# Will this change to a Trainium2 kernel pass its check?

The kernel runs 3 model parts in a row (ditxl, bertb, codegen350) on the 8 cores of one Trainium2 chip. It is written with Tile and Bass and kept as a source tree under src/, which a build step joins into one file. The check builds it, runs it in the instruction-level simulator with the race detector on, and compares the outputs with a reference. The source before the change passes.

## The change

~~~diff
--- a/src/bertb/ff.py
+++ b/src/bertb/ff.py
@@ -51,8 +51,6 @@
         dve.tensor_tensor(t.b_r[:, f, :], out, t.b_x1b[:, f, :], ALU.add).then_inc(s.bd_dve, 1)
 def ln(k):
     t, s = k.t, k.s
-    k.pe.wait_ge(s.ck_act, 6)
-    k.pe.wait_ge(s.ck_dve, 6)
     m = Norm(t.b_r[:], t.b_rb[:], t.b_c[:], t.b_sq[:], t.b_rstd[:], t.b_t[:], t.eps5[:], c.D, STATS, (s.bd_pe, s.bd_dve, s.bd_act), {"pe": 2, "dve": 1, "act": 0})
     norm(k, m, 2, t.b_y[:], t.b_cols[:, c.G_M : c.G_M + 6], t.b_cols[:, c.B_M : c.B_M + 6])
 
--- a/src/bertb/heads.py
+++ b/src/bertb/heads.py
@@ -3,7 +3,7 @@
 from src.bertb import qkv
 from src.ditxl.config import NT as N
 BASE = dict(pe=4 * N + 2, max=2 * N, row=2, exp=2 * N, pv=2, mix=4)
-def run(k):
+def run(k, before, fill):
     t, s, pe = k.t, k.s, k.pe
     a = attn.Heads(c.NT, c.E, c.AUG, c.SCALE, qkv.BANKS, (6, 7), (t.b_qT0, t.b_qT1), (t.b_kT0, t.b_kT1), t.b_vA, t.b_pT, t.b_nmax, t.b_rec, t.b_mix, BASE)
     pe.wait_ge(s.bq_act, 2)
@@ -13,6 +13,7 @@
             qkv.turn_v(k)
             pe.wait_ge(s.bq_act, 4)
         attn.s_tile(k, a, 0, i), attn.maximum(k, a, 0, i)
+    before()
     pe.wait_ge(s.up_act, 10)
-    attn.second_half(k, a)
+    attn.second_half(k, a, fill)
 
--- a/src/bertb/oproj.py
+++ b/src/bertb/oproj.py
@@ -16,7 +16,6 @@
     t, s, pe, dve = k.t, k.s, k.pe, k.dve
     ps = k.bank(TURN, dt=BF)[:, : c.KC * c.L].rearrange("p (f l) -> p f l", l=c.L)
     pe.wait_ge(s.x_bmix, exchange.RECV)
-    pe.wait_ge(s.ro_act, 2)
     for f in range(c.KC):
         last = pe.transpose(ps[:, f, :], t.b_mr[:, f, :], t.ident[: c.L, : c.L])
     last.then_inc(s.bo_pe, 1)
--- a/src/codegen350/keys.py
+++ b/src/codegen350/keys.py
@@ -8,23 +8,28 @@
 def key_t(k, b):
     v, i = tile(k, b)
     return v[:, i, :, :].rearrange("p h e -> p (h e)")
-def turn(k, g, bank):
-    s, pe, engine = k.s, k.pe, (k.act, k.dve)[g % 2]
-    first = c.GROUP * g
+ORDER = (6, 7, 8, 9, 10, 11, 0, 1, 2, 3, 4, 5)
+BANKS = (0, 6, 7)
+def turn(k, r):
+    s, pe, engine = k.s, k.pe, (k.act, k.dve)[r % 2]
+    first = c.GROUP * ORDER[r]
     v, i = tile(k, first)
     if i == 0:
         n = c.KEYS[first // c.PIECE]
         pe.wait_ge(k.ring[n % RING], 16 * (n // RING + 1))
-    if g >= 3:
-        pe.wait_ge((s.ck_act, s.ck_dve)[(g - 3) % 2], (g - 3) // 2 + 1)
-    ps = k.bank(bank, dt=BF)
+    if r >= 3:
+        pe.wait_ge((s.ck_act, s.ck_dve)[(r - 3) % 2], (r - 3) // 2 + 1)
+    ps = k.bank(BANKS[r % 3], dt=BF)
     for b in range(c.GROUP):
         last = pe.transpose(ps[:, 128 * b : 128 * b + 128], v[:, i + b, :, :].rearrange("p h e -> p (h e)"), k.t.ident[:])
     last.then_inc(s.ck_pe, 1)
-    engine.wait_ge(s.ck_pe, g + 1)
+    engine.wait_ge(s.ck_pe, r + 1)
     out, src = v[:, i : i + c.GROUP, :, :].rearrange("p b h e -> p b (h e)"), ps.rearrange("p (b n) -> p b n", n=128)
     if engine is k.act:
         engine.copy(out, src).then_inc(s.ck_act, 1)
     else:
         engine.tensor_copy(out, src).then_inc(s.ck_dve, 1)
+def turned(k, engine, n):
+    engine.wait_ge(k.s.ck_act, n // 2)
+    engine.wait_ge(k.s.ck_dve, n // 2)
 
--- a/src/codegen350/qkv.py
+++ b/src/codegen350/qkv.py
@@ -3,7 +3,6 @@
 from src.common.norm_t import Norm, affine, center, mean_pe, scaled, variance
 from src.common.stream import RING
 from src.codegen350 import config as c
-from src.codegen350.rot import ROT
 BANKS = {"q": 0, "k": 4, "v": 5, "qr": 1, "kr": 2}
 STATS = (6, 7)
 def hand_over(k):
@@ -39,8 +38,6 @@
         dve.wait_ge(s.cq_pe, i + 1)
         dve.tensor_copy(out[:], k.bank(BANKS[n])[:, : c.B]).then_inc(s.cq_dve, 1)
         pe.wait_ge(s.cq_dve, 2 + i)
-        if i == 0:
-            pe.wait_ge(s.cr_dve, ROT)
         pe.matmul(k.bank(BANKS[n + "r"])[:, : c.B], t.c_rot[:], out[:], start=True, stop=True).then_inc(s.cq_pe, 1)
     act.wait_ge(s.cq_pe, 3)
     act.copy(t.c_v[:], k.bank(BANKS["v"])[:, : c.B]).then_inc(s.cq_act, 1)
--- a/src/common/attn.py
+++ b/src/common/attn.py
@@ -82,15 +82,18 @@
     dve.reciprocal(a.rec[:], o[:, :, a.e : a.e + 1]).then_inc(s.at_mix, 1)
     dve.wait_ge(s.at_mix, a.b["mix"] + 2 * h + 1)
     dve.tensor_mul(a.mix[:, :, a.e * h : a.e * h + a.e], o[:, :, : a.e], a.rec[:].to_broadcast([128, n, a.e])).then_inc(s.at_mix, 1)
-def second_half(k, a):
-    n = a.n
+def second_half(k, a, fill=()):
+    n, fill = a.n, iter(fill)
+    more = lambda: next(fill, lambda: None)()
     row(k, a, 0)
     empty_row(k, a, 0, k.act)
     for i in range(n):
         s_tile(k, a, 1, i)
         maximum(k, a, 1, i)
+        more()
         t_tile(k, a, 0, i)
         exp(k, a, 0, i)
+        more()
         if i:
             pv(k, a, 0, i - 1)
     row(k, a, 1)
@@ -100,6 +103,7 @@
     for i in range(n):
         t_tile(k, a, 1, i)
         exp(k, a, 1, i)
+        more()
         if i:
             pv(k, a, 1, i - 1)
     pv(k, a, 1, n - 1)
--- a/src/common/kernel.py
+++ b/src/common/kernel.py
@@ -5,13 +5,13 @@
 BF, F32 = mybir.dt.bfloat16, mybir.dt.float32
 ALU, ACT, AX = mybir.AluOpType, mybir.ActivationFunctionType, mybir.AxisListType
 class Kernel:
-    def __init__(self, tc, ins, outs, sems, plan, slab, psum):
+    def __init__(self, tc, ins, outs, sems, plan, psum):
         nc = tc.nc
         self.tc, self.nc, self.ins, self.outs = tc, nc, ins, outs
         self.pe, self.act, self.dve, self.pool, self.sp = nc.tensor, nc.scalar, nc.vector, nc.gpsimd, nc.sync
         self.s = SimpleNamespace(**{n: tc.alloc_semaphore(n) for n in sems})
         self.t = place_all(nc, plan)
-        self.slab, self.psum = slab, psum
+        self.psum = psum
         self.ring = [getattr(self.s, n) for n in STREAM]
     def bank(self, b, n=1, dt=F32):
         v = self.psum[:, b * BANK : (b + n) * BANK]
--- a/src/common/sems.py
+++ b/src/common/sems.py
@@ -11,5 +11,5 @@
 CODEGEN350 = (
     "rows_c cr_pe cr_dve ck_pe ck_act ck_dve x_hand_c cl_pe cl_dve cl_act cq_pe cq_dve cq_act cs_pe cs_dve cs_act cf_pe cf_act cf_dve x_part x_out"
 ).split()
-NAMES = ["su_pool", "su_dve", "sent", "sent_ff", "sent0", "own0", "at_pe", "at_max", "at_row", "at_exp", "at_pv", "at_mix", *DITXL, *BERTB, *CODEGEN350, *STREAM]
+NAMES = ["su_pool", "su_dve", "end", "sent", "sent_ff", "sent0", "own0", "at_pe", "at_max", "at_row", "at_exp", "at_pv", "at_mix", *DITXL, *BERTB, *CODEGEN350, *STREAM]
 
--- a/src/ditxl/ln1.py
+++ b/src/ditxl/ln1.py
@@ -13,20 +13,20 @@
 def turn(k, j):
     t, s, pe = k.t, k.s, k.pe
     pe.wait_ge(s.ln_nm, j + 1)
-    if j >= 3:
-        pe.wait_ge(s.ln_ev, j - 2)
-        pe.wait_ge(s.ln_evd, j - 2)
-    slot, xh = k.bank(2 * (j % 3), 2, BF), t.d_xh[:, j % 3, :].rearrange("n (p f) -> n p f", f=c.KC)
+    if j >= 2:
+        pe.wait_ge(s.ln_ev, j - 1)
+        pe.wait_ge(s.ln_evd, j - 1)
+    slot, xh = k.bank(3 * (j % 2), 3), t.d_xh[:, j % 3, :].rearrange("n (p f) -> n p f", f=c.KC)
     for f in range(c.KC):
-        at = 128 * f if f < 5 else 1024 + 128 * (f - 5)
-        last = pe.transpose(slot[:, at : at + 128], xh[:, :, f], t.ident[:])
+        last = pe.matmul(slot[:, 128 * f : 128 * f + 128], xh[:, :, f], t.ident[:], start=True, stop=True)
     last.then_inc(s.ln_tp, 1)
 def empty(k, j):
     t, s, act, dve = k.t, k.s, k.act, k.dve
-    slot = k.bank(2 * (j % 3), 2, BF)
+    slot = k.bank(3 * (j % 2), 3)[:, : 128 * c.KC].rearrange("p (f n) -> p f n", n=128)
     out = t.d_xT[:, :, 128 * j : 128 * j + 128]
     act.wait_ge(s.ln_tp, j + 1)
-    act.copy(out[:, 0:5, :], slot[:, 0:640].rearrange("p (f n) -> p f n", n=128)).then_inc(s.ln_ev, 1)
+    act.copy(out[:, 0:4, :], slot[:, 0:4, :])
+    act.copy(out[:, 8, :], slot[:, 8, :]).then_inc(s.ln_ev, 1)
     dve.wait_ge(s.ln_tp, j + 1)
-    dve.tensor_copy(out[:, 5:9, :], slot[:, 1024:1536].rearrange("p (f n) -> p f n", n=128)).then_inc(s.ln_evd, 1)
+    dve.tensor_copy(out[:, 4:8, :], slot[:, 4:8, :]).then_inc(s.ln_evd, 1)
 
--- a/src/main.py
+++ b/src/main.py
@@ -1,7 +1,7 @@
 from concourse import mybir
 from src.common.kernel import Kernel
 from src.common.sems import NAMES
-from src.plan import PLAN, SLAB
+from src.plan import PLAN
 from src.schedule import program
 ALL = ("core_a", "core_b", "hbm")
 def input_shard_spec():
@@ -22,7 +22,7 @@
     return spec
 def tile_stack_ditxl_bertb_codegen350_kernel(tc, ins, outs):
     nc = tc.nc
-    with nc.sbuf_tensor("slab", [128, SLAB // 2], mybir.dt.bfloat16) as slab, nc.psum_tensor("banks", [128, 4096], mybir.dt.float32) as psum:
-        k = Kernel(tc, ins, outs, NAMES, PLAN, slab, psum)
+    with nc.psum_tensor("banks", [128, 4096], mybir.dt.float32) as psum:
+        k = Kernel(tc, ins, outs, NAMES, PLAN, psum)
         program(k)
 
--- a/src/plan.py
+++ b/src/plan.py
@@ -32,9 +32,10 @@
 K3, end = c.key(k3_at, 3, "oproj")
 PLAN = CONST + D_COLS + B_COLS + C_CONSTS + EARLY + D_FF + B_FF + C_VALUES + C_WEIGHTS + MIDDLE + B_OVER_WO + B_OVER_FF
 PLAN += C_WO + ROWS + B_ACTS + B_FIRST + C_ACTS + K0 + K1 + K2 + K3
-SLAB = END - BASE
-FREE = SLAB - end
+FREE = END - BASE - end
 assert values_end <= b_ff_at and k0_end <= MIDDLE_AT and weights_end <= k0_at and over_wo_end <= ff_at and wo_end <= ROWS_AT
 assert c_acts_end <= k2_at and acts_end <= FIRST_AT, (c_acts_end - k2_at, acts_end - FIRST_AT)
 assert FREE >= 0, FREE
+BEFORE = ("c_row", "c_cs", "c_one", "c_csc", "c_swap")
+LAST = {n for n, *_ in C_CONSTS + C_VALUES + C_WEIGHTS + C_WO + C_ACTS + K0 + K1 + K2 + K3 if n not in BEFORE} | {"ident", "ones", "eps5", "b_cols"}
 
--- a/src/schedule.py
+++ b/src/schedule.py
@@ -8,9 +8,10 @@
 from src.codegen350 import keys, rot, scores
 from src.codegen350 import load as cload
 from src.codegen350 import qkv as cqkv
+from src import stream_order as stream
+from src.plan import LAST
 from src.common import exchange, setup
 from src.ditxl import columns, down, heads, ln1, load, mod, oproj, out, own, qkv, stats, up
-from src.stream_order import stream
 BF = mybir.dt.bfloat16
 def start(k):
     k.act.preload_act_table_set("exp_and_others")
@@ -53,32 +54,41 @@
     down.total(k, 0, 1), bqkv.hand_over(k, 1)
     up.up(k, 1, 0)
     down.total(k, 0, 2)
+    up.up(k, 1, 1)
 def bertb(k):
     bqkv.fixed(k)
     boproj.residual(k)
     bqkv.products(k), bqkv.empty(k)
-    up.up(k, 1, 1), up.up(k, 1, 2)
-    bheads.run(k)
+    bheads.run(k, lambda: up.up(k, 1, 2), [lambda m=m: down.down(k, 1, m, m + 1) for m in range(9)])
     boproj.send_mix(k, 8)
+    k.pe.wait_ge(k.s.at_mix, 8)
+    for r in range(4):
+        keys.turn(k, r)
     rot.ranks(k), rot.masks(k)
-    down.down(k, 1, 0, 9)
-    out.rows(k, 0)
+    keys.turned(k, k.pe, 4)
     boproj.project(k), boproj.ln(k)
     down.residual(k, 1)
     for p in range(3):
         down.total(k, 1, p)
-    out.rows(k, 1)
+    out.rows(k, 0), out.rows(k, 1)
     ff.up(k), ff.residual(k)
-    rot.rotation(k, 0)
-    k.pe.wait_ge(k.s.cr_dve, 22)
-    for g in range(keys.GROUPS):
-        keys.turn(k, g, (0, 6, 7)[g % 3])
-    ff.down(k), ff.ln(k)
+    for r in range(4, 8):
+        keys.turn(k, r)
+    ff.down(k)
+    keys.turned(k, k.pe, 8)
+    ff.ln(k)
     cqkv.hand_over(k)
     bout.rows(k)
+    rot.rotation(k, 1)
+    k.pe.wait_ge(k.s.br_act, 1)
+    k.pe.wait_ge(k.s.bd_act, 5)
+    for r in range(8, 12):
+        keys.turn(k, r)
 def codegen350(k):
     cqkv.zero(k)
+    keys.turned(k, k.pe, 12)
     cqkv.ln(k)
+    k.pe.wait_ge(k.s.cr_dve, rot.ROT)
     cqkv.products(k)
     scores.scores(k), scores.maximum(k)
     cff.up(k)
@@ -87,21 +97,26 @@
     scores.values(k)
     cff.share(k), cff.finish(k)
 def program(k):
-    tc, nc = k.tc, k.nc
+    tc, nc, s, t = k.tc, k.nc, k.s, k.t
     k.y0, k.y1 = nc.dram_tensor("y0_rows", [768, 1152], BF), nc.dram_tensor("y1_rows", [384, 768], BF)
-    with tc.tile_critical(name="layers"):
-        stream(k)
+    def store(*pairs):
+        for arm in tc.SwitchCoreId([mybir.EngineType.SP], n=128):
+            if arm.logical % 8 == 0:
+                for out, src in pairs:
+                    nc.sync.dma_start(out, src)
+    with tc.tile_critical(name="ditxl_bertb"):
+        stream.before_codegen(k)
         start(k)
         ditxl(k)
         bertb(k)
+        exchange.wait_rank0(k, k.sp, [s.x_y0_0, s.x_y0_1], 2)
+    store((k.outs[0][:, :], k.y0[:, :]))
+    with tc.tile_critical(name="codegen350", done={(s.end, 1): [v[:] for n, v in vars(t).items() if n in LAST] + [k.psum[:]]}):
+        stream.in_codegen(k)
         codegen350(k)
-        k.dve.wait_ge(k.s.x_out, exchange.RECV)
-        k.pool.wait_ge(k.s.sent, 17 * exchange.SENT)
-        k.pool.wait_ge(k.s.sent_ff, 6 * exchange.SENT)
-        exchange.wait_rank0(k, k.sp, [k.s.x_y0_0, k.s.x_y0_1, k.s.x_y1_0], 3)
-    for arm in tc.SwitchCoreId([mybir.EngineType.SP], n=128):
-        if arm.logical % 8 == 0:
-            nc.sync.dma_start(k.outs[0][:, :], k.y0[:, :])
-            nc.sync.dma_start(k.outs[1][:, :], k.y1[:, :])
-            nc.sync.dma_start(k.outs[2].rearrange("t (r f) -> t r f", r=8), k.t.c_y[:])
+        exchange.wait_rank0(k, k.sp, [s.x_y1_0], 3)
+        k.pool.wait_ge(s.x_out, exchange.RECV)
+        k.pool.wait_ge(s.sent, 17 * exchange.SENT)
+        k.pool.memset(t.c_nm[:], 0.0).then_inc(s.end, 1)
+    store((k.outs[1][:, :], k.y1[:, :]), (k.outs[2].rearrange("t (r f) -> t r f", r=8), t.c_y[:]))
 
--- a/src/stream_order.py
+++ b/src/stream_order.py
@@ -2,7 +2,7 @@
 from src.codegen350 import load as g
 from src.common.exchange import RECV
 from src.ditxl import load as d
-def stream(k):
+def before_codegen(k):
     s, wait = k.s, k.sp.wait_ge
     d.first(k)
     d.second(k)
@@ -25,6 +25,8 @@
     wait(s.sent_ff, 96)
     g.qkv(k)
     g.values(k, 0), g.values(k, 1)
+def in_codegen(k):
+    s, wait = k.s, k.sp.wait_ge
     wait(s.x_hand_c, RECV)
     g.values(k, 2), g.values(k, 3)
     wait(s.bu_pe, 3)
~~~

## Review

The change touches the schedule, the order of key turns, the bank layout of ln1, waits in ff.py, oproj.py and qkv.py, and the split of the critical section. What order do the phases in src/schedule.py have before the change?

~~~text
$ cat -n src/schedule.py | sed -n '1,80p'
1	from concourse import mybir
2	from src.bertb import ff, qkv as bqkv
3	from src.bertb import heads as bheads
4	from src.bertb import load as bload
5	from src.bertb import oproj as boproj
6	from src.bertb import out as bout
7	from src.codegen350 import ff as cff
8	from src.codegen350 import keys, rot, scores
9	from src.codegen350 import load as cload
10	from src.codegen350 import qkv as cqkv
11	from src.common import exchange, setup
12	from src.ditxl import columns, down, heads, ln1, load, mod, oproj, out, own, qkv, stats, up
13	from src.stream_order import stream
14	BF = mybir.dt.bfloat16
15	def start(k):
16	    k.act.preload_act_table_set("exp_and_others")
17	    setup.constants(k)
18	    qkv.fixed(k)
19	    load.rows(k)
20	    bload.rows(k)
21	    cload.rows(k)
22	    stats.own(k, 6)
23	    mod.silu(k, 7)
24	    k.act.preload_act_table_set("natural_log_exp_and_others")
25	    mod.first(k, 7)
26	    columns.columns(k, 4)
27	    columns.second_biases(k)
28	    stats.columns(k, 6)
29	    for j in range(7):
30	        if j < 6:
31	            ln1.scale(k, j), ln1.turn(k, j)
32	        if j:
33	            ln1.empty(k, j - 1)
34	        if j == 2:
35	            mod.first_total(k, 7)
36	    mod.apply_first(k)
37	def ditxl(k):
38	    heads.run(k)
39	    mod.second_total(k, 0)
40	    oproj.send_mix(k)
41	    own.own_rows(k, 2)
42	    bqkv.columns(k, 6)
43	    for u in range(2):
44	        oproj.project(k, u)
45	        oproj.ln2(k, u)
46	        oproj.send_h2(k, u)
47	    for p in range(3):
48	        up.up(k, 0, p)
49	    down.residual(k, 0)
50	    down.down(k, 0, 0, 7)
51	    down.total(k, 0, 0), bqkv.hand_over(k, 0)
52	    down.down(k, 0, 7, 9)
53	    down.total(k, 0, 1), bqkv.hand_over(k, 1)
54	    up.up(k, 1, 0)
55	    down.total(k, 0, 2)
56	def bertb(k):
57	    bqkv.fixed(k)
58	    boproj.residual(k)
59	    bqkv.products(k), bqkv.empty(k)
60	    up.up(k, 1, 1), up.up(k, 1, 2)
61	    bheads.run(k)
62	    boproj.send_mix(k, 8)
63	    rot.ranks(k), rot.masks(k)
64	    down.down(k, 1, 0, 9)
65	    out.rows(k, 0)
66	    boproj.project(k), boproj.ln(k)
67	    down.residual(k, 1)
68	    for p in range(3):
69	        down.total(k, 1, p)
70	    out.rows(k, 1)
71	    ff.up(k), ff.residual(k)
72	    rot.rotation(k, 0)
73	    k.pe.wait_ge(k.s.cr_dve, 22)
74	    for g in range(keys.GROUPS):
75	        keys.turn(k, g, (0, 6, 7)[g % 3])
76	    ff.down(k), ff.ln(k)
77	    cqkv.hand_over(k)
78	    bout.rows(k)
79	def codegen350(k):
80	    cqkv.zero(k)
~~~

The order was shown up to line 80: keys were turned after rot.rotation and before ff.down. The changed code spreads the key turns and interleaves down.down with head attention. Hazards: lost waits, bank sharing of down.down with attention. The interleaving hazard needs the unit 1 banks. On which banks and counts does src/ditxl/down.py run?

~~~text
$ cat -n src/ditxl/down.py | sed -n '1,70p'
1	from src.common import exchange
2	from src.common.kernel import ALU
3	from src.common.stream import RING
4	from src.ditxl import config as c
5	BANKS = ((0, 4, 5), (1, 2, 3))
6	SUM_BANKS = ((0, 4, 5), (1, 2, 3))
7	def down(k, u, first, last_chunk):
8	    t, s, pe, dve = k.t, k.s, k.pe, k.dve
9	    if first == 0:
10	        if u == 0:
11	            for i in (c.WDN, c.WDN + 1):
12	                pe.wait_ge(k.ring[i % RING], 16 * (i // RING + 1))
13	            pe.wait_ge(s.op_act, 12)
14	        else:
15	            pe.wait_ge(s.up_act, 10)
16	            dve.wait_ge(s.sent_ff, 3 * exchange.SENT)
17	    for m in range(first, last_chunk):
18	        if m >= 3:
19	            pe.wait_ge(s.dn_dve, 9 * u + m - 2)
20	        ps = k.bank(BANKS[u][m % 3])[:, :384]
21	        for j, n in enumerate(c.CHUNKS):
22	            if m == 0:
23	                pe.wait_ge(s.up_act, 5 * u + j + 1)
24	            mm = pe.matmul(ps, t.d_wdn[:n, j, 128 * m : 128 * m + 128], t.d_hid[:n, j, :], start=j == 0, stop=j == 4)
25	        mm.then_inc(s.dn_pe, 1)
26	        dve.wait_ge(s.dn_pe, 9 * u + m + 1)
27	        dve.tensor_copy(t.d_part[:, :, m, :], ps.rearrange("p (s l) -> p s l", s=8)).then_inc(s.dn_dve, 1)
28	        if m % 3 == 2:
29	            p = m // 3
30	            k.pool.wait_ge(s.dn_dve, 9 * u + m + 1)
31	            f = slice(m - 2, m + 1)
32	            exchange.scatter(k, t.d_pr[:, u, :, f, :], t.d_part[:, :, f, :], getattr(s, f"x_ff_{u}{p}"), "R p S m l -> S p R m l", s.sent_ff)
33	def residual(k, u):
34	    t, dve = k.t, k.dve
35	    dve.tensor_tensor(t.d_r[:, u], t.d_r[:, u], t.d_mbd[:].unsqueeze(2).to_broadcast([128, c.KC, c.L]), ALU.add).then_inc(k.s.rd_dve, 1)
36	def total(k, u, p):
37	    t, s, pe, dve = k.t, k.s, k.pe, k.dve
38	    ps = k.bank(SUM_BANKS[u][p])[:, : 3 * c.L]
39	    f = slice(3 * p, 3 * p + 3)
40	    pe.wait_ge(getattr(s, f"x_ff_{u}{p}"), exchange.RECV)
41	    pe.wait_ge(s.dn_dve, 9 * u + 7 + p)
42	    for r in range(8):
43	        mm = pe.matmul(ps, t.ident[:], t.d_pr[:, u, r, f, :], start=r == 0, stop=r == 7)
44	    mm.then_inc(s.rd_pe, 1)
45	    dve.wait_ge(s.rd_pe, 3 * u + p + 1)
46	    if p == 0:
47	        dve.wait_ge(s.rd_dve, 10 * u + 1)
48	    for m in range(3):
49	        j = 3 * p + m
50	        dve.scalar_tensor_tensor(t.d_y[:, u, j, :], ps[:, c.L * m : c.L * m + c.L], t.d_mod[:, 3, j : j + 1], t.d_r[:, u, j, :], ALU.mult, ALU.add).then_inc(s.rd_dve, 1)
~~~

The last piece of the unit 1 up projection, up.up(k, 1, 2), moves into the gap before attention's second half. On which banks and counts does src/ditxl/up.py run?

~~~text
$ cat -n src/ditxl/up.py | sed -n '1,40p'
1	from src.common import exchange
2	from src.common.kernel import ACT
3	from src.common.stream import RING
4	from src.ditxl import config as c
5	BANKS = (1, 2, 3, 6, 7)
6	def up(k, u, p):
7	    t, s, pe, act = k.t, k.s, k.pe, k.act
8	    if p == 0 and u == 0:
9	        pe.wait_ge(k.ring[c.WUP % RING], 16 * (c.WUP // RING + 1))
10	    elif p == 0:
11	        pe.wait_ge(s.up_act, 5)
12	    pe.wait_ge(getattr(s, f"x_h2_{u}{p}"), exchange.RECV)
13	    for m, n in enumerate(c.CHUNKS):
14	        for j in range(3 * p, 3 * p + 3):
15	            last = pe.matmul(k.bank(BANKS[m])[:n, :384], t.d_wup[:, j, 128 * m : 128 * m + n], t.d_h2a[:, u, :, j, :], start=j == 0, stop=j == c.KC - 1)
16	        if p == c.PIECES - 1:
17	            last.then_inc(s.up_pe, 1)
18	    if p < c.PIECES - 1:
19	        return
20	    if u == 1:
21	        act.wait_ge(s.dn_pe, 9)
22	    for m, n in enumerate(c.CHUNKS):
23	        act.wait_ge(s.up_pe, 5 * u + m + 1)
24	        act.activation(t.d_hid[:n, m, :], k.bank(BANKS[m])[:n, :384], ACT.Gelu_apprx_tanh, bias=t.d_cols[:n, c.B_UP + m : c.B_UP + m + 1]).then_inc(s.up_act, 1)
~~~

The base counts of the attention heads decide which increments can meet. What does src/bertb/heads.py pass and wait on?

~~~text
$ cat -n src/bertb/heads.py | sed -n '1,30p'
1	from src.common import attn
2	from src.bertb import config as c
3	from src.bertb import qkv
4	from src.ditxl.config import NT as N
5	BASE = dict(pe=4 * N + 2, max=2 * N, row=2, exp=2 * N, pv=2, mix=4)
6	def run(k):
7	    t, s, pe = k.t, k.s, k.pe
8	    a = attn.Heads(c.NT, c.E, c.AUG, c.SCALE, qkv.BANKS, (6, 7), (t.b_qT0, t.b_qT1), (t.b_kT0, t.b_kT1), t.b_vA, t.b_pT, t.b_nmax, t.b_rec, t.b_mix, BASE)
9	    pe.wait_ge(s.bq_act, 2)
10	    pe.wait_ge(s.bq_dve, 2)
11	    for i in range(c.NT):
12	        if i == 2:
13	            qkv.turn_v(k)
14	            pe.wait_ge(s.bq_act, 4)
15	        attn.s_tile(k, a, 0, i), attn.maximum(k, a, 0, i)
16	    pe.wait_ge(s.up_act, 10)
17	    attn.second_half(k, a)
~~~

The lines showed down.py on banks 1, 2, 3 for unit 1 and up.py on 1, 2, 3, 6, 7, with heads.py waiting up_act 10 before second_half. Which banks does src/bertb/qkv.py give attention, and with what waits?

~~~text
$ cat -n src/bertb/qkv.py | sed -n '1,80p'
1	from src.common import exchange
2	from src.common.kernel import ACT, ALU, BF
3	from src.common.stream import RING
4	from src.bertb import config as c
5	from src.bertb.load import ROW_DMAS
6	BANKS = (0, 4, 5)
7	def columns(k, bank):
8	    t, s, pe = k.t, k.s, k.pe
9	    pe.wait_ge(s.rows_b, 16 * ROW_DMAS)
10	    for i in (c.BROWS, c.BROWS + 1):
11	        pe.wait_ge(k.ring[i % RING], 16 * (i // RING + 1))
12	    ps = k.bank(bank, dt=BF)[:, : c.ROWS]
13	    pe.transpose(ps, t.b_rows[:], t.ident[: c.ROWS, : c.ROWS]).then_inc(s.bc_pe, 1)
14	    k.dve.wait_ge(s.bc_pe, 1)
15	    k.dve.tensor_copy(t.b_cols[:], ps).then_inc(s.bc_dve, 1)
16	def fixed(k):
17	    t, s, dve = k.t, k.s, k.dve
18	    dve.wait_ge(s.op_act, 12)
19	    for v in (t.b_qT0, t.b_qT1, t.b_kT0, t.b_kT1):
20	        dve.memset(v[64:128, :], 0.0).then_inc(s.bf_dve, 1)
21	    dve.memset(t.b_vA[:, :, :, c.E : c.E + 1], 1.0).then_inc(s.bf_dve, 1)
22	    dve.wait_ge(s.bf_dve, 4)
23	    for v in (t.b_kT0, t.b_kT1):
24	        dve.memset(v[c.AUG : c.AUG + 1, :], 1.0).then_inc(s.bf_dve, 1)
25	def hand_over(k, p):
26	    t, s = k.t, k.s
27	    f = slice(3 * p, 3 * p + 3)
28	    k.pool.wait_ge(s.rd_dve, 1 + 3 * p + 3)
29	    exchange.gather(k, t.b_xa[:, :, f, :], t.d_y[:, 0, f, :], (s.x_hand0, s.x_hand1)[p], "R p k l -> S p R k l")
30	def products(k):
31	    t, s, pe = k.t, k.s, k.pe
32	    for i in range(3):
33	        w = c.WQKV + i
34	        pe.wait_ge(k.ring[w % RING], 16 * (w // RING + 1))
35	    pe.wait_ge(s.rd_dve, 10)
36	    for p in range(2):
37	        pe.wait_ge((s.x_hand0, s.x_hand1)[p], exchange.RECV)
38	        for i in range(3):
39	            ps = k.bank(BANKS[i])[:, : c.T]
40	            for j in range(3 * p, 3 * p + 3):
41	                last = pe.matmul(ps, t.b_wqkv[:, i, j, :], t.b_xa[:, :, j, :], start=j == 0, stop=j == c.KC - 1)
42	            if p == 1:
43	                last.then_inc(s.bq_pe, 1)
44	def empty(k):
45	    t, s, act, dve = k.t, k.s, k.act, k.dve
46	    order = lambda ps: ps.rearrange("p (s i b) -> p i s b", s=8, i=c.NT)
47	    into = lambda out: out.rearrange("p (i s b) -> p i s b", s=8, i=c.NT)
48	    ps = [k.bank(b)[:, : c.T] for b in BANKS]
49	    act.wait_ge(s.bc_dve, 1)
50	    act.wait_ge(s.bf_dve, 7)
51	    dve.wait_ge(s.bc_dve, 1)
52	    dve.wait_ge(s.bf_dve, 7)
53	    act.wait_ge(s.bq_pe, 1)
54	    dve.wait_ge(s.bq_pe, 2)
55	    for h in range(2):
56	        at = slice(64 * h, 64 * h + 64)
57	        act.activation(into((t.b_qT0, t.b_qT1)[h][:64, :]), order(ps[0][at]), ACT.Identity, bias=t.b_cols[:64, c.B_Q + h : c.B_Q + h + 1]).then_inc(s.bq_act, 1)
58	        dve.tensor_scalar(into((t.b_kT0, t.b_kT1)[h][:64, :]), order(ps[1][at]), t.b_cols[:64, c.B_K + h : c.B_K + h + 1], None, ALU.add).then_inc(s.bq_dve, 1)
59	    act.wait_ge(s.bq_pe, 3)
60	    act.copy(into(t.b_vT[:]), order(ps[2])).then_inc(s.bq_act, 1)
61	def turn_v(k):
62	    t, s, pe, act = k.t, k.s, k.pe, k.act
63	    pe.wait_ge(s.bq_act, 3)
64	    ps = k.bank(BANKS[2], dt=BF)[:, : c.T]
65	    for i in range(c.NT):
66	        last = pe.transpose(ps[:, 128 * i : 128 * i + 128], t.b_vT[:, 128 * i : 128 * i + 128], t.ident[:])
67	    last.then_inc(s.bq_pe, 1)
68	    act.wait_ge(s.bq_pe, 4)
69	    act.copy(t.b_vA[:, :, :, : c.E], ps.rearrange("p (i h e) -> p i h e", i=c.NT, h=2)).then_inc(s.bq_act, 1)
~~~

The banks in attention are 0, 4, 5 for the slots and 6, 7 for the outputs, disjoint from 1, 2, 3 of unit 1's down. The change drops waits for ck_act and ck_dve in ln and moves turned waits before it. Which banks and counts does src/bertb/ff.py use?

~~~text
$ cat -n src/bertb/ff.py | sed -n '1,60p'
1	from src.common.kernel import ACT, ALU
2	from src.common.norm_t import Norm, norm
3	from src.common.stream import RING
4	from src.bertb import config as c
5	UP, DOWN, STATS = (1, 2, 3), (4, 5), (6, 7)
6	PER = c.HC // 3
7	def up(k):
8	    t, s, pe, act = k.t, k.s, k.pe, k.act
9	    pe.wait_ge(s.rows_u, 16)
10	    pe.wait_ge(s.ro_act, 4)
11	    for q in range(3):
12	        out = k.bank(UP[q])[:, : PER * c.L]
13	        for i in range(PER):
14	            m = PER * q + i
15	            if m % 6 == 0:
16	                n = c.WUP[m // 6]
17	                w = (t.b_wup0, t.b_wup1, t.b_wup2, t.b_wup3)[m // 6]
18	                pe.wait_ge(k.ring[n % RING], 16 * (n // RING + 1))
19	            o = out[:, c.L * i : c.L * i + c.L]
20	            pe.matmul(o, t.b_up[:], t.ident[: c.HC, m : m + 1].to_broadcast([c.HC, c.L]), start=True, stop=False)
21	            for j in range(c.KC):
22	                if m == 0:
23	                    pe.wait_ge(s.bo_dve, 7 + j)
24	                last = pe.matmul(o, w[:, j, 128 * (m % 6) : 128 * (m % 6) + 128], t.b_x1[:, j, :], start=False, stop=j == c.KC - 1)
25	        last.then_inc(s.bu_pe, 1)
26	        act.wait_ge(s.bu_pe, q + 1)
27	        act.activation(t.b_hid[:, PER * q : PER * q + PER, :], out.rearrange("p (m l) -> p m l", l=c.L), ACT.Gelu_apprx_tanh).then_inc(s.bu_act, 1)
28	def residual(k):
29	    t, s, dve = k.t, k.s, k.dve
30	    dve.wait_ge(s.bo_dve, 12)
31	    dve.tensor_tensor(t.b_x1b[:], t.b_x1[:], t.b_cols[:, c.B_DOWN : c.B_DOWN + 6].unsqueeze(2).to_broadcast([128, c.KC, c.L]), ALU.add).then_inc(s.bd_dve, 1)
32	def down(k):
33	    t, s, pe, dve = k.t, k.s, k.pe, k.dve
34	    for q in range(3):
35	        pe.wait_ge(s.bu_act, q + 1)
36	        for n in ((0, 1), (2,), (3,))[q]:
37	            n = c.WDN[n]
38	            pe.wait_ge(k.ring[n % RING], 16 * (n // RING + 1))
39	        for f in range(c.KC):
40	            out = k.bank(DOWN[f // 3])[:, c.L * (f % 3) : c.L * (f % 3) + c.L]
41	            for j in range(PER * q, PER * q + PER):
42	                w = (t.b_wdn0, t.b_wdn1, t.b_wdn2, t.b_wdn3)[j // 6]
43	                last = pe.matmul(out, w[:, j % 6, 128 * f : 128 * f + 128], t.b_hid[:, j, :], start=j == 0 and f % 3 == 0, stop=j == c.HC - 1, skip_group_check=True)
44	            if q == 2 and f % 3 == 2:
45	                last.then_inc(s.bd_pe, 1)
46	    dve.wait_ge(s.bd_dve, 1)
47	    for g in range(2):
48	        dve.wait_ge(s.bd_pe, g + 1)
49	        f = slice(3 * g, 3 * g + 3)
50	        out = k.bank(DOWN[g])[:, : 3 * c.L].rearrange("p (f l) -> p f l", l=c.L)
51	        dve.tensor_tensor(t.b_r[:, f, :], out, t.b_x1b[:, f, :], ALU.add).then_inc(s.bd_dve, 1)
52	def ln(k):
53	    t, s = k.t, k.s
54	    k.pe.wait_ge(s.ck_act, 6)
55	    k.pe.wait_ge(s.ck_dve, 6)
56	    m = Norm(t.b_r[:], t.b_rb[:], t.b_c[:], t.b_sq[:], t.b_rstd[:], t.b_t[:], t.eps5[:], c.D, STATS, (s.bd_pe, s.bd_dve, s.bd_act), {"pe": 2, "dve": 1, "act": 0})
57	    norm(k, m, 2, t.b_y[:], t.b_cols[:, c.G_M : c.G_M + 6], t.b_cols[:, c.B_M : c.B_M + 6])
~~~

out.rows for unit 0 now runs after the totals, and its sends and waits decide the pool order. What does src/ditxl/out.py wait for and send?

~~~text
$ cat -n src/ditxl/out.py | sed -n '1,40p'
1	from src.common import exchange
2	from src.common.kernel import BF
3	from src.ditxl import config as c
4	BANKS = ((0, 4), (1, 2))
5	def rows(k, u):
6	    t, s, pe, act = k.t, k.s, k.pe, k.act
7	    pe.wait_ge(s.rd_dve, 10 * u + 10)
8	    for i, (b, f0, n) in enumerate(((BANKS[u][0], 0, 5), (BANKS[u][1], 5, 4))):
9	        ps = k.bank(b, dt=BF)[: c.L, :]
10	        for f in range(n):
11	            last = pe.transpose(ps[:, 128 * f : 128 * f + 128], t.d_y[:, u, f0 + f, :], t.ident[:])
12	        last.then_inc(s.ro_pe, 1)
13	        act.wait_ge(s.ro_pe, 2 * u + i + 1)
14	        act.copy(t.d_out[:, u, 128 * f0 : 128 * (f0 + n)], ps[:, : 128 * n]).then_inc(s.ro_act, 1)
15	    h = c.HALVES[u]
16	    k.pool.wait_ge(s.ro_act, 2 * u + 2)
17	    exchange.to_rank0(k, lambda r: k.y0[384 * h + c.L * r : 384 * h + c.L * (r + 1), :], t.d_out[:, u, :], (s.x_y0_0, s.x_y0_1)[u])
~~~

The final waits change engine and some vanish, and wait_rank0 is called twice. How do sends, counts and wait_rank0 work in src/common/exchange.py?

~~~text
$ cat -n src/common/exchange.py | sed -n '1,70p'
1	from concourse.replica_groups import CoreAddress, get_dma_mask_from_physical, logical_to_physical_core_id
2	RECV = 16
3	SENT = 16
4	TO0 = 4
5	def gather(k, every, mine, sem, pattern):
6	    k.pool.remote_dma_broadcast_einops(every, mine, sem, k.s.sent, repeat=pattern)
7	def scatter(k, every, mine, sem, pattern, sent=None):
8	    k.pool.remote_dma_broadcast_einops(every, mine, sem, sent or k.s.sent, rearrange=pattern)
9	def to_rank0(k, dst_of, src, sem):
10	    for arm in k.pool.switch_core_id(n=128):
11	        rank = arm.logical % 8
12	        if rank == 0:
13	            k.pool.dma_start(dst_of(0), src).then_inc(k.s.own0, 16)
14	            continue
15	        here = logical_to_physical_core_id(arm.logical)
16	        there = logical_to_physical_core_id(arm.logical - rank)
17	        mask, engines = get_dma_mask_from_physical(here, there), 0
18	        for bit in range(16):
19	            if mask >> bit & 1 and bin(engines).count("1") < TO0:
20	                engines |= 1 << bit
21	        peer = CoreAddress.from_physical(there)
22	        k.pool.remote_dma(dst_of(rank), src, sem, k.s.sent0, peer.pnc, peer.rid, engines)
23	def wait_rank0(k, engine, sems, sends):
24	    for arm in engine.switch_core_id(n=128):
25	        if arm.logical % 8:
26	            engine.wait_ge(k.s.sent0, sends * TO0)
27	            continue
28	        engine.wait_ge(k.s.own0, 16 * sends)
29	        for sem in sems:
30	            engine.wait_ge(sem, 7 * TO0)
~~~

The key turns 8 to 11 rely on br_act 1 and bd_act 5. Which banks does src/bertb/out.py use and what does it count?

~~~text
$ cat -n src/bertb/out.py | sed -n '1,40p'
1	from src.common import exchange
2	from src.common.kernel import BF
3	from src.bertb import config as c
4	BANK = 0
5	def rows(k):
6	    t, s, pe, act = k.t, k.s, k.pe, k.act
7	    pe.wait_ge(s.bd_dve, 11)
8	    ps = k.bank(BANK, dt=BF)[: c.L, : c.D]
9	    for f in range(c.KC):
10	        last = pe.transpose(ps[:, 128 * f : 128 * f + 128], t.b_y[:, f, :], t.ident[:])
11	    last.then_inc(s.br_pe, 1)
12	    act.wait_ge(s.br_pe, 1)
13	    act.copy(t.b_out[:], ps).then_inc(s.br_act, 1)
14	    k.pool.wait_ge(s.br_act, 1)
15	    exchange.to_rank0(k, lambda r: k.y1[c.L * r : c.L * (r + 1), :], t.b_out[:], s.x_y1_0)
~~~

Src lines show a new hazard: out.rows and bout.rows raise sent0 and own0 three times, while the new wait_rank0 with 2 sends waits only for part of them. For the key turns, the count bd_act 5 must cover the last reads of banks 6 and 7. How do the norm steps in src/common/norm_t.py count on ACT and DVE?

~~~text
$ cat -n src/common/norm_t.py | sed -n '1,75p'
1	from src.common.kernel import ACT, ALU
2	class Norm:
3	    def __init__(self, r, rb, c, sq, rstd, t, eps, width, banks, sems, base, sums=None):
4	        self.r, self.rb, self.c, self.sq, self.rstd, self.t, self.eps, self.width = r, rb, c, sq, rstd, t, eps, width
5	        self.banks, self.pe, self.dve, self.act, self.base = banks, *sems, base
6	        self.chunks, self.tokens = r.shape[1], r.shape[2]
7	        self.sums = list(range(self.chunks)) if sums is None else sums
8	def copies(k, m, groups):
9	    n = m.chunks // groups
10	    for g in range(groups):
11	        k.act.wait_ge(m.dve, m.base["dve"] + g + 1)
12	        k.act.copy(m.rb[:, n * g : n * g + n, :], m.r[:, n * g : n * g + n, :]).then_inc(m.act, 1)
13	def mean_pe(k, m, groups):
14	    n = m.chunks // groups
15	    ps = k.bank(m.banks[0])[:, : m.tokens]
16	    for i, j in enumerate(m.sums):
17	        if i < m.chunks and i % n == 0:
18	            k.pe.wait_ge(m.act, m.base["act"] + i // n + 1)
19	        last = k.pe.matmul(ps, k.t.ones[:], m.rb[:, j, :], start=i == 0, stop=i == len(m.sums) - 1)
20	    last.then_inc(m.pe, 1)
21	def center(k, m, groups):
22	    shape = [128, m.chunks, m.tokens]
23	    ps = k.bank(m.banks[0])[:, : m.tokens].unsqueeze(1).to_broadcast(shape)
24	    k.dve.wait_ge(m.pe, m.base["pe"] + 1)
25	    k.dve.wait_ge(m.dve, m.base["dve"] + groups)
26	    k.dve.scalar_tensor_tensor(m.c, ps, 1.0 / m.width, m.r, ALU.mult, ALU.subtract, reverse1=True).then_inc(m.dve, 1)
27	    k.act.wait_ge(m.dve, m.base["dve"] + groups + 1)
28	    k.act.activation(m.sq, m.c, ACT.Square, scale=float(m.width) ** -0.5).then_inc(m.act, 1)
29	def variance(k, m, groups):
30	    ps = k.bank(m.banks[1])[:, : m.tokens]
31	    k.pe.wait_ge(m.act, m.base["act"] + groups + 1)
32	    for i, j in enumerate(m.sums):
33	        last = k.pe.matmul(ps, k.t.ones[:], m.sq[:, j, :], start=i == 0, stop=i == len(m.sums) - 1)
34	    last.then_inc(m.pe, 1)
35	    k.act.wait_ge(m.pe, m.base["pe"] + 2)
36	    k.act.activation(m.rstd, ps, ACT.Ln, bias=m.eps).then_inc(m.act, 1)
37	    k.act.wait_ge(m.act, m.base["act"] + groups + 2)
38	    k.act.activation(m.rstd, m.rstd, ACT.Exp, scale=-0.5).then_inc(m.act, 1)
39	def scaled(k, m, groups):
40	    k.dve.wait_ge(m.act, m.base["act"] + groups + 3)
41	    k.dve.tensor_mul(m.t, m.c, m.rstd.unsqueeze(1).to_broadcast([128, m.chunks, m.tokens])).then_inc(m.dve, 1)
42	def affine(k, m, groups, out, gain, bias, of=None):
43	    k.dve.wait_ge(m.dve, m.base["dve"] + groups + 2)
44	    for j in range(out.shape[1]):
45	        i = j if of is None else of[j]
46	        k.dve.tensor_scalar(out[:, j, :], m.t[:, i, :], gain[:, j : j + 1], bias[:, j : j + 1], ALU.mult, ALU.add).then_inc(m.dve, 1)
47	def norm(k, m, groups, out, gain, bias, of=None):
48	    copies(k, m, groups)
49	    mean_pe(k, m, groups)
50	    center(k, m, groups)
51	    variance(k, m, groups)
52	    scaled(k, m, groups)
53	    affine(k, m, groups, out, gain, bias, of)
~~~

The hazard of the mixed increments on own0 and sent0 stays open. Does src/common/stream.py hold a load back until the previous increment of its ring semaphore, unlike sent0 and own0 in exchange.py?

~~~text
$ cat -n src/common/stream.py | sed -n '1,30p'
1	RING = 10
2	NAMES = [f"stream{i}" for i in range(RING)]
3	def issue(k, first, loads):
4	    for i, (dst, src) in enumerate(loads, first):
5	        if i >= RING:
6	            k.sp.wait_ge(k.ring[i % RING], 16 * (i // RING))
7	        k.sp.dma_start(dst, src).then_inc(k.ring[i % RING], 16)
8	def issue_by_rank(k, first, count, loads_of):
9	    for i in range(first, first + count):
10	        if i >= RING:
11	            k.sp.wait_ge(k.ring[i % RING], 16 * (i // RING))
12	    for arm in k.sp.switch_core_id(n=128):
13	        for i, (dst, src) in enumerate(loads_of(arm.logical % 8), first):
14	            k.sp.dma_start(dst, src).then_inc(k.ring[i % RING], 16)
~~~

The answer is yes: stream.py lines 6 and 11 hold each reuse of a ring semaphore until its earlier increments are in. exchange.py lines 13 and 22 have no such wait for own0 and sent0.

## Verdict

1. Unit 1 down uses banks 1, 2, 3, attention 0, 4, 5, 6, 7. up_act 10 stands before second_half.
2. Key turns use banks 0, 6, 7. at_mix 8, turned 4, 8 and 12, ro_act 4 (ff.py 10), br_act 1 and bd_act 5 order them.
3. Weightiest: the old code waited once for 3 sends, the complete count. The new SP wait takes 2: sent0 8, or own0 32 on rank 0.
4. bout.rows adds a third send in the same section, which waits for br_act (bertb/out.py 14), not for that SP wait. Its increments can stand in for those of a y0 send.
5. The x_y0 semaphores do not cover rank 0's own copy. This stays a likely finding: semaphore race.

Forecast: semaphore race.

## The check

~~~text
tile_stack_ditxl_bertb_codegen350.py: 42 modules, 1659 lines
E   concourse.bass_interp.WorkerRaceCondition: Worker process crashed during simulation: 2 (exit code 1), 3 (exit code 1), 4 (exit code 1), 5 (exit code 1), 6 (exit code 1), 7 (exit code 1), 8 (exit code 1)
E   Worker 2 raised bass_rust.SemaphoreRace: Pool (I-4677) increments semaphore 106 from 8 to 12 and is not ordered after SP (I-5006)'s wait for it >= 8, which can be met by Pool (I-3706) (incremented it to 4), Pool (I-3979) (incremented it to 8) and also by Pool (I-3979) (incremented it to 8) and this update: on hardware the wait may pass after either.
E   (The other workers' errors are in this exception's `raised`, and on stderr.)
1 failed
~~~

## Finding the cause

The run confirmed the mixed increments: Pool raises semaphore 106 from 8 to 12, unordered with the SP wait for 8. exchange.py lines 13, 22, 26 and 28 hold the shared counters. Does a separate pair of counters for the y1 send remove the race?

Worker 2 names Pool (I-4677) raising semaphore 106 from 8 to 12, unordered with SP's wait for 8. On ranks other than 0 this matches sent0: to_rank0 (src/common/exchange.py 22) adds TO0 = 4 for each send, two for y0 and a third for y1 in bout.rows (src/bertb/out.py 15). The changed program waits on SP with wait_rank0 and 2 sends, so for 2 * 4 = 8, while Pool issues the y1 send after br_act 1 without regard to SP. The added line with 2 in src/schedule.py set this off; the old wait took all 3 sends. Rank 0 has the same fault on own0: its wait for 32 can be met while the y1 copy adds a third 16. The fix tried here gives the y1 send counters of its own.

~~~diff
--- a/src/bertb/out.py
+++ b/src/bertb/out.py
@@ -12,5 +12,5 @@
     act.wait_ge(s.br_pe, 1)
     act.copy(t.b_out[:], ps).then_inc(s.br_act, 1)
     k.pool.wait_ge(s.br_act, 1)
-    exchange.to_rank0(k, lambda r: k.y1[c.L * r : c.L * (r + 1), :], t.b_out[:], s.x_y1_0)
+    exchange.to_rank0(k, lambda r: k.y1[c.L * r : c.L * (r + 1), :], t.b_out[:], s.x_y1_0, 1)
 
--- a/src/common/exchange.py
+++ b/src/common/exchange.py
@@ -6,11 +6,12 @@
     k.pool.remote_dma_broadcast_einops(every, mine, sem, k.s.sent, repeat=pattern)
 def scatter(k, every, mine, sem, pattern, sent=None):
     k.pool.remote_dma_broadcast_einops(every, mine, sem, sent or k.s.sent, rearrange=pattern)
-def to_rank0(k, dst_of, src, sem):
+def to_rank0(k, dst_of, src, sem, y=0):
+    own, sent = getattr(k.s, f"own{y}"), getattr(k.s, f"sent{y}")
     for arm in k.pool.switch_core_id(n=128):
         rank = arm.logical % 8
         if rank == 0:
-            k.pool.dma_start(dst_of(0), src).then_inc(k.s.own0, 16)
+            k.pool.dma_start(dst_of(0), src).then_inc(own, 16)
             continue
         here = logical_to_physical_core_id(arm.logical)
         there = logical_to_physical_core_id(arm.logical - rank)
@@ -19,13 +20,14 @@
             if mask >> bit & 1 and bin(engines).count("1") < TO0:
                 engines |= 1 << bit
         peer = CoreAddress.from_physical(there)
-        k.pool.remote_dma(dst_of(rank), src, sem, k.s.sent0, peer.pnc, peer.rid, engines)
-def wait_rank0(k, engine, sems, sends):
+        k.pool.remote_dma(dst_of(rank), src, sem, sent, peer.pnc, peer.rid, engines)
+def wait_rank0(k, engine, sems, sends, y=0):
+    own, sent = getattr(k.s, f"own{y}"), getattr(k.s, f"sent{y}")
     for arm in engine.switch_core_id(n=128):
         if arm.logical % 8:
-            engine.wait_ge(k.s.sent0, sends * TO0)
+            engine.wait_ge(sent, sends * TO0)
             continue
-        engine.wait_ge(k.s.own0, 16 * sends)
+        engine.wait_ge(own, 16 * sends)
         for sem in sems:
             engine.wait_ge(sem, 7 * TO0)
 
--- a/src/common/sems.py
+++ b/src/common/sems.py
@@ -11,5 +11,5 @@
 CODEGEN350 = (
     "rows_c cr_pe cr_dve ck_pe ck_act ck_dve x_hand_c cl_pe cl_dve cl_act cq_pe cq_dve cq_act cs_pe cs_dve cs_act cf_pe cf_act cf_dve x_part x_out"
 ).split()
-NAMES = ["su_pool", "su_dve", "end", "sent", "sent_ff", "sent0", "own0", "at_pe", "at_max", "at_row", "at_exp", "at_pv", "at_mix", *DITXL, *BERTB, *CODEGEN350, *STREAM]
+NAMES = ["su_pool", "su_dve", "end", "sent", "sent_ff", "sent0", "own0", "sent1", "own1", "at_pe", "at_max", "at_row", "at_exp", "at_pv", "at_mix", *DITXL, *BERTB, *CODEGEN350, *STREAM]
 
--- a/src/schedule.py
+++ b/src/schedule.py
@@ -114,7 +114,7 @@
     with tc.tile_critical(name="codegen350", done={(s.end, 1): [v[:] for n, v in vars(t).items() if n in LAST] + [k.psum[:]]}):
         stream.in_codegen(k)
         codegen350(k)
-        exchange.wait_rank0(k, k.sp, [s.x_y1_0], 3)
+        exchange.wait_rank0(k, k.sp, [s.x_y1_0], 1, 1)
         k.pool.wait_ge(s.x_out, exchange.RECV)
         k.pool.wait_ge(s.sent, 17 * exchange.SENT)
         k.pool.memset(t.c_nm[:], 0.0).then_inc(s.end, 1)
~~~

The race on the counter of the sends to rank 0 should go away, because the wait for 8 then meets the two y0 sends alone and y1 has its own pair. The check likely passes; a second fault that the first one hid, such as at the section boundary, remains possible.

~~~text
tile_stack_ditxl_bertb_codegen350.py: 42 modules, 1661 lines
Relative error of output 0 in the simulator: 2.426e-03
Relative error of output 1 in the simulator: 5.659e-03
Relative error of output 2 in the simulator: 7.353e-03
1 passed
~~~

The fix was run again with one part left out at a time (lines of the changed kernel):
- src/bertb/out.py:15: needed; without it: E   concourse.bass_interp.WorkerRaceCondition: Worker process crashed during simulation: 2 (exit code 1), 3 (exit code 1), 4 (exit code 1), 5 (exit code 1), 6 (exit code 1), 7 (exit code 1), 8 (exit c
- src/common/exchange.py:9: needed; without it: E   NameError: name 'sent' is not defined
- src/common/exchange.py:13: needed; without it: E   concourse.bass_interp.WorkerRaceCondition: Worker process crashed during simulation: 1 (exit code 1)
- src/common/exchange.py:22: needed; without it: E   NameError: name 'sent' is not defined
- src/common/exchange.py:26: needed; without it: E   concourse.bass_interp.WorkerRaceCondition: Worker process crashed during simulation: 2 (exit code 1), 3 (exit code 1), 4 (exit code 1), 5 (exit code 1), 6 (exit code 1), 7 (exit code 1), 8 (exit c
- src/common/exchange.py:28: not needed, the check passes without it.
- src/common/sems.py:14: needed; without it: E   AttributeError: 'types.SimpleNamespace' object has no attribute 'own1'. Did you mean: 'own0'?
- src/schedule.py:117: needed; without it: E   concourse.bass_interp.DeadlockException: Deadlock detected!

What is left of the fix, which passes:

~~~diff
--- a/src/bertb/out.py
+++ b/src/bertb/out.py
@@ -12,5 +12,5 @@
     act.wait_ge(s.br_pe, 1)
     act.copy(t.b_out[:], ps).then_inc(s.br_act, 1)
     k.pool.wait_ge(s.br_act, 1)
-    exchange.to_rank0(k, lambda r: k.y1[c.L * r : c.L * (r + 1), :], t.b_out[:], s.x_y1_0)
+    exchange.to_rank0(k, lambda r: k.y1[c.L * r : c.L * (r + 1), :], t.b_out[:], s.x_y1_0, 1)
 
--- a/src/common/exchange.py
+++ b/src/common/exchange.py
@@ -6,11 +6,12 @@
     k.pool.remote_dma_broadcast_einops(every, mine, sem, k.s.sent, repeat=pattern)
 def scatter(k, every, mine, sem, pattern, sent=None):
     k.pool.remote_dma_broadcast_einops(every, mine, sem, sent or k.s.sent, rearrange=pattern)
-def to_rank0(k, dst_of, src, sem):
+def to_rank0(k, dst_of, src, sem, y=0):
+    own, sent = getattr(k.s, f"own{y}"), getattr(k.s, f"sent{y}")
     for arm in k.pool.switch_core_id(n=128):
         rank = arm.logical % 8
         if rank == 0:
-            k.pool.dma_start(dst_of(0), src).then_inc(k.s.own0, 16)
+            k.pool.dma_start(dst_of(0), src).then_inc(own, 16)
             continue
         here = logical_to_physical_core_id(arm.logical)
         there = logical_to_physical_core_id(arm.logical - rank)
@@ -19,11 +20,12 @@
             if mask >> bit & 1 and bin(engines).count("1") < TO0:
                 engines |= 1 << bit
         peer = CoreAddress.from_physical(there)
-        k.pool.remote_dma(dst_of(rank), src, sem, k.s.sent0, peer.pnc, peer.rid, engines)
-def wait_rank0(k, engine, sems, sends):
+        k.pool.remote_dma(dst_of(rank), src, sem, sent, peer.pnc, peer.rid, engines)
+def wait_rank0(k, engine, sems, sends, y=0):
+    own, sent = getattr(k.s, f"own{y}"), getattr(k.s, f"sent{y}")
     for arm in engine.switch_core_id(n=128):
         if arm.logical % 8:
-            engine.wait_ge(k.s.sent0, sends * TO0)
+            engine.wait_ge(sent, sends * TO0)
             continue
         engine.wait_ge(k.s.own0, 16 * sends)
         for sem in sems:
--- a/src/common/sems.py
+++ b/src/common/sems.py
@@ -11,5 +11,5 @@
 CODEGEN350 = (
     "rows_c cr_pe cr_dve ck_pe ck_act ck_dve x_hand_c cl_pe cl_dve cl_act cq_pe cq_dve cq_act cs_pe cs_dve cs_act cf_pe cf_act cf_dve x_part x_out"
 ).split()
-NAMES = ["su_pool", "su_dve", "end", "sent", "sent_ff", "sent0", "own0", "at_pe", "at_max", "at_row", "at_exp", "at_pv", "at_mix", *DITXL, *BERTB, *CODEGEN350, *STREAM]
+NAMES = ["su_pool", "su_dve", "end", "sent", "sent_ff", "sent0", "own0", "sent1", "own1", "at_pe", "at_max", "at_row", "at_exp", "at_pv", "at_mix", *DITXL, *BERTB, *CODEGEN350, *STREAM]
 
--- a/src/schedule.py
+++ b/src/schedule.py
@@ -114,7 +114,7 @@
     with tc.tile_critical(name="codegen350", done={(s.end, 1): [v[:] for n, v in vars(t).items() if n in LAST] + [k.psum[:]]}):
         stream.in_codegen(k)
         codegen350(k)
-        exchange.wait_rank0(k, k.sp, [s.x_y1_0], 3)
+        exchange.wait_rank0(k, k.sp, [s.x_y1_0], 1, 1)
         k.pool.wait_ge(s.x_out, exchange.RECV)
         k.pool.wait_ge(s.sent, 17 * exchange.SENT)
         k.pool.memset(t.c_nm[:], 0.0).then_inc(s.end, 1)
~~~

## Why

In the changed src/schedule.py, SP waits with wait_rank0 for 2 sends, so for sent0 at 8 on ranks other than 0. Pool raises sent0 by 4 for each y0 send and again for the y1 send in src/bertb/out.py, which waits for br_act 1, not for SP. The run reported a SemaphoreRace: Pool raised semaphore 106, by these counts sent0, from 8 to 12, not ordered after SP's wait for 8. With sent1 and own1 for y1 the check passed. With line 13 of src/common/exchange.py left out of that fix, so that rank 0's copies all raise own0, worker 1 ended in a WorkerRaceCondition; its detail was not printed.

In these runs, a wait on sent0 for part of its sends failed while a later send was unordered with it; waits for the full total of sent0 held.

Read before the verdict: src/schedule.py:1-80, src/ditxl/down.py:1-70, src/ditxl/up.py:1-40, src/bertb/heads.py:1-30, src/bertb/qkv.py:1-80, src/bertb/ff.py:1-60, src/ditxl/out.py:1-40, src/common/exchange.py:1-70, src/bertb/out.py:1-40, src/common/norm_t.py:1-75, src/common/stream.py:1-30.
